# Will this change to a Trainium2 kernel pass its check?

The kernel runs 3 model parts in a row (mamba780, stable3, mt5d) on the 8 cores of one Trainium2 chip. It is written with Tile and Bass and kept as a source tree under src/, which a build step joins into one file. The check builds it, runs it in the instruction-level simulator with the race detector on, and compares the outputs with a reference. The source before the change passes.

## The change

~~~diff
--- a/src/common/stream.py
+++ b/src/common/stream.py
@@ -49,8 +49,8 @@
     def __init__(self, core, region, blocks, per_tile, cols, name):
         self.core, self.per_tile = core, per_tile
         self.tiles = [region.tile([P, per_tile, cols], BF, name=f"{name}{i}") for i in range(blocks // per_tile)]
-    def load(self, src):
-        for i, tile in enumerate(self.tiles):
+    def load(self, src, first=0, last=None):
+        for i, tile in list(enumerate(self.tiles))[first:last]:
             rows = src[i * self.per_tile * P : (i + 1) * self.per_tile * P, :]
             self.core.stream.load(tile, (tile[:], rows_by_block(rows, P)))
     def block(self, k, first, last):
--- /dev/null
+++ b/src/handover.py
@@ -0,0 +1,27 @@
+from src.common.exchange import Exchange
+from src.common.types import BF, CORES
+from src.mt5d import config as t
+from src.stable3 import config as s
+from src.stable3 import oproj
+class Handover:
+    def __init__(self, core, w):
+        self.core, self.w = core, w
+        keep = core.consts.keep
+        self.size = CORES * s.HEADS * s.B
+        self.every = w.late.tile([s.E, self.size + s.PAD], BF, name="s_every")
+        core.nc.vector.memset(self.every[:, self.size :], 0.0)
+        self.x2 = keep.tile([s.B, CORES, s.NEAR], BF, name="x2")
+        self.t_qkv = keep.tile([t.T, 3, CORES, t.COLS], BF, name="t_qkv")
+        mixes = self.every[:, : self.size].rearrange("e (r f) -> e r f", r=CORES)
+        self.exchange = Exchange(core, mixes, self.x2[:], self.t_qkv[:])
+    def mixes(self, own):
+        self.exchange.send(own[:].rearrange("e b n -> e (b n)"))
+        return self.every
+    def near(self, out, x):
+        own = oproj.near(self.core, self.w, self.every, out, x)
+        self.exchange.send(own[:])
+        return self.x2
+    def qkv(self, own):
+        self.exchange.send(own[:], patterns=["R p n f -> S p n R f"])
+        return self.t_qkv[:].rearrange("p n r f -> p n (r f)")
+
--- a/src/mamba780/plan.py
+++ b/src/mamba780/plan.py
@@ -18,9 +18,10 @@
         self._small(core)
         stream.small(core, self.w_dt_rows[:], ins["mamba780_w_dt"].rearrange("(j p) h -> j (p h)", p=P), "sync")
         self.w_pg.load(w_u[:, c.INNER : c.INNER + c.PG])
+        self.w_z.load(ins["mamba780_w_z"], last=1)
         core.pid = nc.partition_id()
         self.w_u.load(stream.columns(w_u, core, 0, c.VAL, c.VAL))
-        self.w_z.load(ins["mamba780_w_z"][:, :])
+        self.w_z.load(ins["mamba780_w_z"], first=1)
         core.stream.load(self.w_o, (self.w_o[:], stream.rows_by_block(ins["mamba780_w_o"][:, :], P)))
     def _small(self, core):
         ins, acts = core.ins, self.acts
--- a/src/mt5d/layer.py
+++ b/src/mt5d/layer.py
@@ -15,16 +15,23 @@
     mixed = attention.Attention(core, w, heads, c.MB, P, ((4, 6), 2, 4), "t_ca").run(scores, value)
     return attention.add_projection(core, w, x, mixed, w.w["co"], SLOTS, 1, "t_x2")
 def mlp_half(core, w, x, far):
+    t, n = w.acts.tile, CORES * c.HB * c.T
+    every_h = t([P, CORES, c.KD * c.MINE], BF, name="t_everyh")
+    every_x = t([P, CORES, c.KD * c.MINE], F32, name="t_everyx")
+    hidden = t([P, n + c.PAD], BF, name="t_everyhid")
+    core.nc.vector.memset(hidden[:, n:], 0.0)
+    rows = core.arena.over("t_wqkv", [c.T, CORES, c.COLS], F32, name="t_everyy")
+    by_sender = hidden[:, :n].rearrange("p (r f) -> p r f", r=CORES)
+    exchange = Exchange(core, every_h[:], every_x[:], by_sender, far.buffer()[:], rows[:])
     h = norm.columns(core, w, x, 2, 1, "t_hm")
-    every = w.acts.tile([P, CORES, c.KD * c.MINE], BF, name="t_everyh")
-    every_x = w.acts.tile([P, CORES, c.KD * c.MINE], F32, name="t_everyx")
-    Exchange(core, every[:], every_x[:]).send(*(s[:].rearrange("p j q -> p (j q)") for s in (h, x)))
+    exchange.send(*(s[:].rearrange("p j q -> p (j q)") for s in (h, x)))
     far.part()
-    hid = mlp.hidden(core, w, every)
-    every = mlp.exchange(core, w, hid)
+    exchange.send(mlp.hidden(core, w, every_h)[:].rearrange("p m t -> p (m t)"))
     far.part()
-    far.send()
-    y = mlp.down(core, w, every)
-    rows = output.residual(core, w, every_x)
-    output.finish(core, w, rows, y)
+    exchange.send(far.own()[:])
+    far.store()
+    y = mlp.down(core, w, hidden)
+    x = output.residual(core, w, every_x)
+    exchange.send(y[:])
+    output.finish(core, w, x, rows)
 
--- a/src/mt5d/mlp.py
+++ b/src/mt5d/mlp.py
@@ -1,4 +1,3 @@
-from src.common.exchange import gather
 from src.common.matmul import chain
 from src.common.types import ACT, ALU, BF, CORES, F32, P
 from src.mt5d import config as c
@@ -15,13 +14,6 @@
     out = t([P, c.HB, c.T], BF, name="t_hid")
     nc.vector.tensor_tensor(out[:], act[:], parts["up"][:], op=ALU.mult)
     return out
-def exchange(core, w, hid):
-    nc, t = core.nc, w.acts.tile
-    n = CORES * c.HB * c.T
-    every = t([P, n + c.PAD], BF, name="t_everyhid")
-    nc.vector.memset(every[:, n:], 0.0)
-    gather(core, every[:, :n].rearrange("p (r f) -> p r f", r=CORES), hid[:].rearrange("p m t -> p (m t)"))
-    return every
 def down(core, w, every):
     nc, t = core.nc, w.acts.tile
     ps = core.arena.bank(6, [P, c.COLS], name="t_yps")
--- a/src/mt5d/output.py
+++ b/src/mt5d/output.py
@@ -1,4 +1,3 @@
-from src.common.exchange import gather
 from src.common.transpose import transpose
 from src.common.types import ALU, BF, CORES, F32, P
 from src.mt5d import config as c
@@ -12,11 +11,9 @@
     out = core.arena.over("t_wcq", [c.T, c.D], F32, name="t_xrows")
     nc.scalar.copy(out[:].rearrange("t (j p) -> t j p", p=P), ps[:])
     return out
-def finish(core, w, rows, y):
-    nc, t = core.nc, w.acts.tile
-    every = core.arena.over("t_wqkv", [c.T, CORES, c.COLS], F32, name="t_everyy")
-    gather(core, every[:], y[:])
-    out = t([c.T, c.D], BF, name="t_out")
-    nc.vector.tensor_tensor(out[:], every[:].rearrange("t r f -> t (r f)"), rows[:], op=ALU.add)
+def finish(core, w, x, every):
+    nc = core.nc
+    out = w.acts.tile([c.T, c.D], BF, name="t_out")
+    nc.vector.tensor_tensor(out[:], every[:].rearrange("t r f -> t (r f)"), x[:], op=ALU.add)
     nc.sync.dma_start(out=core.outs[2][:, :], in_=out[:])
 
--- a/src/mt5d/selfattn.py
+++ b/src/mt5d/selfattn.py
@@ -1,8 +1,7 @@
 from concourse import bass
-from src.common.exchange import gather
 from src.common.matmul import chain
 from src.common.transpose import transpose
-from src.common.types import ALU, BF, CORES, P
+from src.common.types import ALU, BF, P
 from src.mt5d import attention
 from src.mt5d import config as c
 from src.mt5d.blocks import PAIRS
@@ -23,10 +22,7 @@
     chain(nc, ps[:], [(h[:, j, :], w.w["qkv"][:, :, j, :]) for j in range(c.KD)])
     own = t([c.T, 3, c.COLS], BF, name="t_qkvown")
     nc.vector.tensor_copy(own[:], ps[:])
-    every = t([c.T, 3, CORES, c.COLS], BF, name="t_qkv")
-    gather(core, every[:], own[:], "R p n f -> S p n R f")
-    core.stream.hold(every)
-    return every[:].rearrange("p n r f -> p n (r f)")
+    return own
 def run(core, w, rows, x, mask, heads):
     nc, t = core.nc, w.acts.tile
     banks = [core.arena.bank(5 + i, [P, c.KD, c.T], BF, name=f"t_qktps{i}") for i in range(2)]
--- a/src/schedule.py
+++ b/src/schedule.py
@@ -1,5 +1,6 @@
 from src.common.consts import Consts
 from src.common.warm import Warmer
+from src.handover import Handover
 from src.mamba780 import layer as mamba
 from src.mamba780 import outproj as mamba_out
 from src.mamba780 import plan as mamba_plan
@@ -56,6 +57,7 @@
     out = stable_plan.Output(core)
     out.load("near")
     own = qkv.own_scores(core, prod, own)
+    handover = Handover(core, s)
     sc, sm = scores.CacheScores(core, s, kt, spread), softmax.Softmax(core, s)
     mix = values.Mix(core, s, tab, sm.p)
     sc.chunk(CHUNK)
@@ -82,6 +84,7 @@
     t.load_memory()
     t.load_qkv()
     t.load_memory_weights()
+    t.load_square("o")
     mix.group_total(1)
     mix.group_total(2)
     mix.begin(new, v)
@@ -90,19 +93,19 @@
     mix.chunk(5, cached)
     mix.fold(range(3, 5))
     mix.fold(range(5, 6))
-    mixes = oproj.exchange(core, s, mix.finish())
+    mixes = handover.mixes(mix.finish())
     memt = mt5_memory.transposed(core, t)
     keys, vals = mt5_memory.project(core, t, memt)
     mask = mt5_self.causal(core, t)
     h_self, h_cross = Heads(core, t, PAIRS, "t_qself"), Heads(core, t, SLOTS, "t_qcross")
     Warmer(core, 7, "mixes").run(8)
-    x2 = oproj.near(core, s, mixes, out, y0)
+    x2 = handover.near(out, y0)
     stream.hold(x2)
-    t.load_square("o")
+    t.load_square("cq")
     Warmer(core, 7, "x2").run(6)
     h, x0 = mt5_norm.first(core, t, x2)
-    rows = mt5_self.project(core, t, h)
-    t.load_square("cq")
+    rows = handover.qkv(mt5_self.project(core, t, h))
+    stream.hold(handover.t_qkv)
     t.load_square("co")
     t.load_gate_up()
     t.load_down()
--- a/src/stable3/oproj.py
+++ b/src/stable3/oproj.py
@@ -1,16 +1,9 @@
 from concourse import bass
-from src.common.exchange import gather
 from src.common.matmul import chain
 from src.common.types import BF, CORES, P
 from src.stable3 import config as c
 def residual(core, x, first, width):
     return core.consts.shift[:], x[:, bass.ds(core.pid * width + first, width)]
-def exchange(core, w, mixed):
-    n = CORES * c.HEADS * c.B
-    every = w.late.tile([c.E, n + c.PAD], BF, name="s_every")
-    core.nc.vector.memset(every[:, n:], 0.0)
-    gather(core, every[:, :n].rearrange("e (r f) -> e r f", r=CORES), mixed[:].rearrange("e b n -> e (b n)"))
-    return every
 def head(every, h):
     first = h // c.HEADS * c.HEADS * c.B + h % c.HEADS
     return every[:, first : first + c.HEADS * (P - 1) + 1 : c.HEADS]
@@ -20,12 +13,10 @@
     chain(core.nc, ps[:], pairs + [(head(every, h), out.near[:, h, :]) for h in range(c.D // c.E)])
     own = w.late.tile([c.B, c.NEAR], BF, name="s_ynear")
     core.nc.vector.tensor_copy(own[:], ps[: c.B, :])
-    x2 = core.consts.keep.tile([c.B, CORES, c.NEAR], BF, name="x2")
-    gather(core, x2[:], own[:])
-    return x2
+    return own
 class Far:
     def __init__(self, core, w, every, out, x, x2):
-        self.core, self.w, self.every, self.out, self.x, self.x2 = core, w, every, out, x, x2
+        self.core, self.w, self.mixes, self.out, self.x, self.x2 = core, w, every, out, x, x2
         self.done, self.heads = 0, c.D // c.E
     def part(self):
         if self.done == 0:
@@ -33,14 +24,17 @@
             lhsT, rhs = residual(self.core, self.x, c.X2, c.FAR)
             self.core.nc.tensor.matmul(self.ps[:], lhsT=lhsT, rhs=rhs, start=True, stop=False)
         for h in range(self.done, self.done + self.heads // 2):
-            self.core.nc.tensor.matmul(self.ps[:], lhsT=head(self.every, h), rhs=self.out.far[:, h, :], start=False, stop=h == self.heads - 1)
+            self.core.nc.tensor.matmul(self.ps[:], lhsT=head(self.mixes, h), rhs=self.out.far[:, h, :], start=False, stop=h == self.heads - 1)
         self.done += self.heads // 2
-    def send(self):
-        core, late = self.core, self.w.late.tile
-        own = late([c.B, c.FAR], BF, name="s_yfar")
-        core.nc.vector.tensor_copy(own[:], self.ps[: c.B, :])
-        rest = late([c.B, CORES, c.FAR], BF, name="s_rest")
-        gather(core, rest[:], own[:], stream="side")
-        core.nc.sync.dma_start(out=core.outs[1][:, : c.X2], in_=self.x2[:].rearrange("p r f -> p (r f)"))
-        core.nc.sync.dma_start(out=core.outs[1][:, c.X2 :], in_=rest[:].rearrange("p r f -> p (r f)"))
+    def own(self):
+        own = self.w.late.tile([c.B, c.FAR], BF, name="s_yfar")
+        self.core.nc.vector.tensor_copy(own[:], self.ps[: c.B, :])
+        return own
+    def buffer(self):
+        self.every = self.w.late.tile([c.B, CORES, c.FAR], BF, name="s_rest")
+        return self.every
+    def store(self):
+        sync, out = self.core.nc.sync, self.core.outs[1]
+        sync.dma_start(out=out[:, : c.X2], in_=self.x2[:].rearrange("p r f -> p (r f)"))
+        sync.dma_start(out=out[:, c.X2 :], in_=self.every[:].rearrange("p r f -> p (r f)"))
 
~~~

## Review

The diff builds one Exchange in src/handover.py with three outputs and one in mlp_half of src/mt5d/layer.py with five, and passes a patterns argument. Which semaphores, counts and waits does src/common/exchange.py set per buffer and per send?

~~~text
$ cat -n src/common/exchange.py | sed -n '1,70p'
1	from src.common.types import CORES
2	GROUP = [list(range(CORES))]
3	TO_ALL = "R p f -> S p R f"
4	BY_RECEIVER = "R p (S f) -> S p R f"
5	class Exchange:
6	    def __init__(self, core, *outs, stream=None):
7	        self.outs = outs
8	        self.scope = core.tc.collective(replica_groups=GROUP, shared_outs=list(outs), sems=len(outs), stream=stream)
9	        self.cc = self.scope.__enter__()
10	        self.sent = 0
11	    def send(self, *sources, patterns=None):
12	        cc, first = self.cc, self.sent
13	        self.sent += len(sources)
14	        outs, sems = self.outs[first : self.sent], cc.sems[first : self.sent]
15	        patterns = patterns or [TO_ALL] * len(sources)
16	        incs = []
17	        for dst, src, sem, pattern in zip(outs, sources, sems, patterns):
18	            form = {"rearrange" if pattern == BY_RECEIVER else "repeat": pattern}
19	            incs.append(cc.remote_dma_broadcast_einops(dst, src, remote_sem=sem, **form))
20	        for dst, sem, inc in zip(outs, sems, incs):
21	            cc.wait_inc(sem, inc, acquire=[dst])
22	        if self.sent == len(self.outs):
23	            self.scope.__exit__(None, None, None)
24	def gather(core, dst, src, pattern=TO_ALL, stream=None):
25	    Exchange(core, dst, stream=stream).send(src, patterns=[pattern])
~~~

Exchange makes tc.collective at line 8 with one semaphore per output, enters it at line 9, calls wait_inc with acquire of the single destination at line 21 and exits after the last send at line 23. Where do the libraries define collective, wait_inc and the broadcast, which decide the entry barrier, slot release and default stream?

~~~text
$ grep -rnE 'def collective|shared_outs|def wait_inc|def remote_dma_broadcast_einops|class .*Collective' lib/concourse
(library or docs, not printed)
~~~

The search pointed to TileCollectiveContext at lib/concourse/tile.py 603, wait_inc at 727 and the broadcast at 952. From that result: what does the context's contract say about when entry makes peers' buffers safe, and what may happen while the scope is still open?

~~~text
$ cat -n lib/concourse/tile.py | sed -n '603,682p'
(library or docs, not printed)
~~~

The Pool queue carries both the ready signal and the transfers of a collective. Hazards: early landing in memory still used, an inner collective inside an open scope, Pool blocking. From the src/schedule.py hunks: what stands between the Handover construction and its sends?

~~~text
$ cat -n src/schedule.py | sed -n '20,99p'
20	    m = mamba_plan.Weights(core)
21	    m_out = mamba_out.Output(core, m)
22	    s = stable_plan.Weights(core)
23	    for i in range(3):
24	        s.load(i)
25	    kt = stable_keys.Transposer(core)
26	    for i in range(6):
27	        kt.load(i)
28	    s.load_small(core)
29	    t_gains = mt5_plan.Gains(core)
30	    m_out.send(*mamba.front(core, m))
31	    warm = Warmer(core, 0, "fold")
32	    tab = tables.Tables(core, s)
33	    s.small_vectors(core)
34	    t_gains = t_gains.columns(core)
35	    bias = fold.Bias(core, s)
36	    bias.add(0, warm)
37	    fold.weights(core, s, 0, warm)
38	    y0 = m_out.finish()
39	    bias.add(1, warm)
40	    fold.weights(core, s, 1)
41	    bias.add(2, warm)
42	    fold.weights(core, s, 2)
43	    bias.diagonals(m.acts)
44	    bias_rows = bias.rows()
45	    cached = stable_plan.Values(core)
46	    kt.pump(CHUNK)
47	    xn = norm.normalized(core, s, y0)
48	    kt.pump(4, act_only=True, banks=(0, 1, 6, 7))
49	    h = norm.transposed(core, s, xn)
50	    kt.pump(1, act_only=True)
51	    rows, v = qkv.project(core, s, h, bias_rows)
52	    kt.pump(3, act_only=True)
53	    turned, prod, own = qkv.turned(core, s, rows)
54	    kt.pump(4, act_only=True)
55	    spread = scores.spread_queries(core, s, tab, turned, kt)
56	    out = stable_plan.Output(core)
57	    out.load("near")
58	    own = qkv.own_scores(core, prod, own)
59	    sc, sm = scores.CacheScores(core, s, kt, spread), softmax.Softmax(core, s)
60	    mix = values.Mix(core, s, tab, sm.p)
61	    sc.chunk(CHUNK)
62	    sc.chunk(CHUNK)
63	    sm.row_parts(0, sc.out)
64	    sc.chunk()
65	    sm.row_maximum(0, own, 2)
66	    sc.chunk()
67	    sm.exponents(0, sc.out, 3)
68	    sm.row_parts(1, sc.out)
69	    sc.chunk()
70	    sm.row_maximum(1, own, 2)
71	    sc.chunk()
72	    sm.exponents(1, sc.out, 3)
73	    sm.row_parts(2, sc.out)
74	    mix.group_total(0)
75	    mix.chunk(0, cached)
76	    sm.row_maximum(2, own, 2)
77	    for i in range(1, 4):
78	        mix.chunk(i, cached)
79	    sm.exponents(2, sc.out, 3)
80	    new = sm.new_weights(own)
81	    t = mt5_plan.Weights(core, t_gains)
82	    t.load_memory()
83	    t.load_qkv()
84	    t.load_memory_weights()
85	    mix.group_total(1)
86	    mix.group_total(2)
87	    mix.begin(new, v)
88	    mix.fold(range(0, 3))
89	    mix.chunk(4, cached)
90	    mix.chunk(5, cached)
91	    mix.fold(range(3, 5))
92	    mix.fold(range(5, 6))
93	    mixes = oproj.exchange(core, s, mix.finish())
94	    memt = mt5_memory.transposed(core, t)
95	    keys, vals = mt5_memory.project(core, t, memt)
96	    mask = mt5_self.causal(core, t)
97	    h_self, h_cross = Heads(core, t, PAIRS, "t_qself"), Heads(core, t, SLOTS, "t_qcross")
98	    Warmer(core, 7, "mixes").run(8)
99	    x2 = oproj.near(core, s, mixes, out, y0)
~~~

Handover is constructed after line 58, before CacheScores, softmax and Mix; memory collisions there and the t weights made at line 81 stay open. The tiles s_every and s_rest come from w.late, and the Output is stable_plan's. From that: where in src/stable3/plan.py do late and Values lie?

~~~text
$ cat -n src/stable3/plan.py | sed -n '1,75p'
1	from src.common import stream, vectors
2	from src.common.types import BF, F32, P
3	from src.common.vectors import rows_of
4	from src.stable3 import config as c
5	CHUNK = 16
6	class Weights:
7	    def __init__(self, core):
8	        self.core, self.width = core, 3 * c.COLS
9	        region = core.arena.region("wqkv")
10	        self.small = core.arena.region("l2")
11	        self.late = core.arena.region("l2b")
12	        self.tiles, self.at = [], {}
13	        for i, (first, count) in enumerate(c.TILES):
14	            blocks = list(range(first, first + count))
15	            blocks += [k + c.KX for k in blocks if k + c.KX < c.KD]
16	            self.at.update({k: (i, n) for n, k in enumerate(blocks)})
17	            size = len(blocks) * self.width
18	            t = region.tile([P, size + 8], BF, name=f"s_wqkv{i}")
19	            core.nc.vector.memset(t[:, size:], 0.0)
20	            self.tiles.append(t)
21	    def load(self, i):
22	        t, (first, count) = self.tiles[i], c.TILES[i]
23	        parts = []
24	        for j, n in enumerate("qkv"):
25	            src = self.core.ins["stable3_w_" + n]
26	            for at, start in ((0, first),) + (((count, first + c.KX),) if first + c.KX < c.KD else ()):
27	                rows = stream.rows_by_block(src[start * P : (start + count) * P, :], P)
28	                dst = t[:, at * self.width : (at + count) * self.width].rearrange("p (k c) -> p k c", k=count)
29	                parts.append((dst[:, :, j * c.COLS : (j + 1) * c.COLS], rows))
30	        self.core.stream.load(t, *parts)
31	    def blocks_of(self, tile):
32	        return [k for k, (i, _) in self.at.items() if i == tile]
33	    def columns(self, k, first, last):
34	        tile, n = self.at[k]
35	        return self.tiles[tile][:, n * self.width + first : n * self.width + last]
36	    def load_small(self, core):
37	        ins, small = core.ins, core.consts.keep
38	        self.rows = small.tile([2 * c.KD, P], BF, name="s_rows")
39	        for i, n in enumerate(("g_a", "b_a")):
40	            stream.small(core, self.rows[i * c.KD : (i + 1) * c.KD, :], rows_of(ins["stable3_" + n]), "gpsimd")
41	        self.angle_row = small.tile([1, 2 * c.HALF], BF, name="s_anglerow")
42	        for i, n in enumerate(("cos", "sin")):
43	            stream.small(core, self.angle_row[:, i * c.HALF : (i + 1) * c.HALF], ins["stable3_" + n][:, :], "gpsimd")
44	    def small_vectors(self, core):
45	        nc, t = core.nc, self.small.tile
46	        ps = vectors.columns(core, self.rows, 6, "s_rowps")
47	        self.gains, self.gains32 = t([P, 2, c.KD], BF, name="s_gains"), t([P, 2, c.KD], F32, name="s_gains32")
48	        for tile in (self.gains, self.gains32):
49	            nc.vector.tensor_copy(tile[:].rearrange("p i k -> p (i k)"), ps[:])
50	        ps = vectors.on_all_partitions(core, self.angle_row, c.B, 6, "s_angleps")
51	        self.angles = t([c.B, 2, c.HALF], F32, name="s_angles")
52	        nc.vector.tensor_copy(self.angles[:].rearrange("b i e -> b (i e)"), ps[:])
53	def cache_view(cache, first, count):
54	    return cache[first : first + count].rearrange("b h (p s) e -> (h p) b (s e)", s=c.SLO)
55	SLOT = CHUNK * c.SLO * c.E * 2
56	class Keys:
57	    def __init__(self, core):
58	        self.core, self.at = core, core.arena.region("kt").at
59	        self.raw = []
60	        for i in range(c.B // CHUNK):
61	            t = core.arena.place(self.at + (i + 1) * SLOT, [P, CHUNK, c.SLO * c.E], BF, f"s_kin{i}")
62	            self.raw.append(t)
63	    def load(self, i):
64	        t = self.raw[i]
65	        self.core.stream.load(t, (t[:], cache_view(self.core.ins["stable3_k_past"], i * CHUNK, CHUNK)))
66	    def transposed_chunk(self, i):
67	        return self.core.arena.place(self.at + i * SLOT, [P, CHUNK // 2 * c.BLOCKS, P], BF, f"s_kt{i}")
68	class Values:
69	    def __init__(self, core):
70	        region = core.arena.region("vc")
71	        self.chunks = []
72	        for i in range(c.B // CHUNK):
73	            if i == c.B // CHUNK - 1:
74	                region = core.arena.region("vlast")
75	            t = region.tile([P, CHUNK, c.SLO * c.E], BF, name=f"s_v{i}")
~~~

The tile x2 and the moved t_qkv come from core.consts.keep, and t_everyy is placed over t_wqkv by core.arena.over. From those names in the diff: which places create regions, so that lifetimes and overlap can be worked out?

~~~text
$ grep -rnE 'Arena|Region|arena\.|region\(|def (tile|over|bank|close|top|low)|keep|\.late|\.free|release' src
src/main.py:2:from src.common.arena import Arena
src/main.py:30:def tile_stack_mamba780_stable3_mt5d_kernel(tc, ins, outs):
src/main.py:33:        core = Core(tc, ins, outs, Arena(sbuf, psum))
src/stable3/norm.py:26:        ps = core.arena.bank(bank, [P, blocks, P], BF, name=f"s_xt{bank}")
src/stable3/values.py:10:        nc, t, parts = core.nc, w.late.tile, len(c.PARTS)
src/stable3/values.py:14:        self.total = core.arena.bank(5, [P, c.B, c.HEADS], name="s_lps")
src/stable3/values.py:16:        self.folded = core.arena.over("s_qspread", [P, c.PAIRS, parts, c.HEADS], BF, name="s_pv")
src/stable3/values.py:23:        core, nc, t, parts = self.core, self.core.nc, self.w.late.tile, len(c.PARTS)
src/stable3/values.py:32:        self.sums = core.arena.bank(0, [P, c.PAIRS, 2, c.HEADS], name="s_ops")
src/stable3/values.py:39:        ps = core.arena.bank((4, 7, 2)[i % 3], [P, PAIRS_A_CHUNK, parts, c.HEADS], name=f"s_pvps{i}")
src/stable3/tables.py:23:        ps = core.arena.bank(7, [P, c.BLOCKS, c.E], BF, name="s_foldps")
src/stable3/plan.py:9:        region = core.arena.region("wqkv")
src/stable3/plan.py:10:        self.small = core.arena.region("l2")
src/stable3/plan.py:11:        self.late = core.arena.region("l2b")
src/stable3/plan.py:37:        ins, small = core.ins, core.consts.keep
src/stable3/plan.py:58:        self.core, self.at = core, core.arena.region("kt").at
src/stable3/plan.py:61:            t = core.arena.place(self.at + (i + 1) * SLOT, [P, CHUNK, c.SLO * c.E], BF, f"s_kin{i}")
src/stable3/plan.py:67:        return self.core.arena.place(self.at + i * SLOT, [P, CHUNK // 2 * c.BLOCKS, P], BF, f"s_kt{i}")
src/stable3/plan.py:70:        region = core.arena.region("vc")
src/stable3/plan.py:74:                region = core.arena.region("vlast")
src/stable3/plan.py:84:        region = core.arena.region("so")
src/stable3/fold.py:10:        self.ps = core.arena.bank(3, [P, BLOCKS], name="s_biasps")
src/stable3/fold.py:32:        ps = core.arena.bank(4, [c.B, 2, 512], name="s_biasrowps")
src/stable3/scores.py:12:        ps = core.arena.bank(2 + k % 3, [P, c.PAIRS, 2, c.HEADS], name=f"s_qsps{k}")
src/stable3/scores.py:31:            self.ps = self.core.arena.bank(5 + bank, [P, PAIRS_A_BANK, c.COMBOS, c.HEADS], name=f"s_sps{bank}")
src/stable3/softmax.py:21:        ps = self.core.arena.bank(bank, [c.B, c.HEADS, c.SHI], name=f"s_maxps{g}")
src/stable3/softmax.py:29:        ps = core.arena.bank(bank, [P, GROUP], name=f"s_maxrow{g}")
src/stable3/qkv.py:8:    ps = core.arena.bank(4, [c.B, 2, 512], name="s_qkvps")
src/stable3/qkv.py:33:    ps = core.arena.bank(6, [c.E, c.HEADS, c.B], BF, name="s_qtps")
src/stable3/oproj.py:10:    every = w.late.tile([c.E, n + c.PAD], BF, name="s_every")
src/stable3/oproj.py:18:    ps = core.arena.bank(5, [P, c.NEAR], name="s_nearps")
src/stable3/oproj.py:21:    own = w.late.tile([c.B, c.NEAR], BF, name="s_ynear")
src/stable3/oproj.py:23:    x2 = core.consts.keep.tile([c.B, CORES, c.NEAR], BF, name="x2")
src/stable3/oproj.py:32:            self.ps = self.core.arena.bank(0, [P, c.FAR], name="s_farps")
src/stable3/oproj.py:39:        core, late = self.core, self.w.late.tile
src/stable3/keys.py:25:            ps = self.core.arena.bank(banks[self.done % len(banks)], [P, PER_BANK, P], BF, name=f"s_ktps{self.done}")
src/mamba780/mix.py:7:    ps = core.arena.bank(6, [P, c.T], name="m_linkps")
src/mamba780/mix.py:14:    ps = core.arena.bank(2, [P, c.VB, P], BF, name="m_valps")
src/mamba780/mix.py:31:    ps = core.arena.bank(3, [P, c.VB, c.T], name="m_mixps")
src/mamba780/mix.py:50:    total = core.arena.bank(2, [P, 1], name="m_sqps")
(96 lines in all)
~~~

Late is region l2b, small is l2, the key tiles sit at kt and values at vc and vlast; offsets are not in those lines. The second search showed Arena in src/common/arena.py, imported by src/main.py, and src/stable3/plan.py line 84 with region so. What table of region bases does the arena use, and what do over and place check?

~~~text
$ cat -n src/common/arena.py | sed -n '1,60p'
1	from src.common.types import BF, BYTES, F32
2	BANK = 2048
3	SBUF_PLAN = {
4	    "kt": (0, 71_680),
5	    "vc": (71_680, 51_200),
6	    "vlast": (61_440, 10_240),
7	    "l1": (71_680, 51_200),
8	    "wqkv": (122_880, 38_496),
9	    "so": (122_880, 20_480),
10	    "l2b": (143_360, 17_920),
11	    "mw": (161_376, 33_952),
12	    "l2": (161_376, 33_952),
13	    "keep": (195_328, 17_248),
14	    "tw": (0, 61_440),
15	    "tm": (71_680, 51_200),
16	    "l3": (161_376, 33_952),
17	}
18	def size_of(shape, dtype):
19	    need = BYTES[dtype]
20	    for n in shape[1:]:
21	        need *= n
22	    return -(-need // 32) * 32
23	class Region:
24	    def __init__(self, arena, name):
25	        self.arena, self.name = arena, name
26	        self.at, self.size = SBUF_PLAN[name]
27	        self.end = self.at + self.size
28	    def tile(self, shape, dtype=BF, name=None):
29	        need = size_of(shape, dtype)
30	        assert self.at + need <= self.end, f"region {self.name} is full at {name}: {need} > {self.end - self.at}"
31	        offset, self.at = self.at, self.at + need
32	        return self.arena.place(offset, shape, dtype, name)
33	class Arena:
34	    def __init__(self, sbuf, psum):
35	        self.sbuf, self.psum = sbuf, psum
36	        self.places = {}
37	    def region(self, name):
38	        return Region(self, name)
39	    def place(self, offset, shape, dtype, name):
40	        self.places[name] = (offset, size_of(shape, dtype))
41	        return self.sbuf.tile(list(shape), dtype, offset=offset, name=name)
42	    def over(self, old, shape, dtype=BF, name=None):
43	        at, size = self.places[old]
44	        assert size_of(shape, dtype) <= size, f"{name} does not fit over {old}"
45	        return self.place(at, shape, dtype, name)
46	    def bank(self, first, shape, dtype=F32, name=None):
47	        return self.psum.tile(list(shape), dtype, offset=first * BANK, name=name)
~~~

The table shows l2b at 143360 over wqkv (122880 to 161376), keep at 195328 with 17248 bytes, tw at 0 over kt, and l3 over l2. The over method checks size alone. The diff moves load_square("o") before the mixes and t_qkv into keep: where does src/mt5d/plan.py, imported by schedule's mt5_plan, place the square weights, t_wqkv and t_wcq?

~~~text
$ cat -n src/mt5d/plan.py | sed -n '1,80p'
1	from src.common import stream, vectors
2	from src.common.types import BF, CORES, P
3	from src.mt5d import config as c
4	class Gains:
5	    def __init__(self, core):
6	        self.rows = core.consts.keep.tile([3 * c.KD, P], BF, name="t_rows")
7	        for i, n in enumerate(("g_a", "g_c", "g_m")):
8	            stream.small(core, self.rows[i * c.KD : (i + 1) * c.KD, :], vectors.rows_of(core.ins["mt5d_" + n]), "gpsimd")
9	    def columns(self, core):
10	        ps = vectors.columns(core, self.rows, 6, "t_rowps")
11	        out = core.consts.keep.tile([P, 3, c.KD], BF, name="t_gains")
12	        core.nc.vector.tensor_copy(out[:].rearrange("p i j -> p (i j)"), ps[:])
13	        return out
14	class Weights:
15	    def __init__(self, core, gains):
16	        self.core = core
17	        self.region, self.mem_side = core.arena.region("tw"), core.arena.region("tm")
18	        self.acts = core.arena.region("l3")
19	        self.w = {}
20	        self.gains = gains
21	    def load_qkv(self):
22	        w = self.w["qkv"] = self.region.tile([P, 3, c.KD, c.COLS], BF, name="t_wqkv")
23	        parts = [(w[:, i, :, :], stream.rows_by_block(self._dram(n), P)) for i, n in enumerate("qkv")]
24	        self.core.stream.load(w, *parts)
25	    def load_memory(self):
26	        load = self.core.stream.load
27	        self.mem = self.region.tile([P, c.MB, c.D], BF, name="t_mem")
28	        load(self.mem, (self.mem[:], self.core.ins["mt5d_mem"].rearrange("(p m) d -> p m d", m=c.MB)))
29	    def load_memory_weights(self):
30	        load = self.core.stream.load
31	        for n in ("ck", "cv"):
32	            w = self.w[n] = self.region.tile([P, c.KD, c.SLOT], BF, name="t_w" + n)
33	            load(w, (w[:], stream.rows_by_block(self._dram(n), P)))
34	    def load_square(self, n):
35	        if n == "co":
36	            w = self.w[n] = self.region.tile([c.SLOT, CORES * c.D], BF, name="t_wco")
37	            src = stream.rows_by_block(self._dram(n), c.SLOT)
38	            self.core.stream.load(w, (w[:].rearrange("p (j c) -> p j c", j=CORES), src))
39	            return
40	        size = c.KD * c.D
41	        w = self.region.tile([P, size + c.PAD], BF, name="t_w" + n)
42	        if n == "cq":
43	            self.core.nc.gpsimd.memset(w[:, size:], 0.0)
44	        self.w[n] = w
45	        dst = w[:, :size].rearrange("p (j c) -> p j c", j=c.KD)
46	        self.core.stream.load(w, (dst, stream.rows_by_block(self._dram(n), P)))
47	    def load_gate_up(self):
48	        load = self.core.stream.load
49	        for n in ("gate", "up"):
50	            w = self.w[n] = self.region.tile([P, c.KD, c.HID], BF, name="t_w" + n)
51	            load(w, (w[:], stream.rows_by_block(self._dram(n), P)))
52	    def load_down(self):
53	        load = self.core.stream.load
54	        w = self.w["down"] = self.region.tile([P, CORES * c.HB, c.COLS], BF, name="t_wdown")
55	        load(w, (w[:], stream.rows_by_block(self._dram("down"), P)))
56	    def _dram(self, n):
57	        return self.core.ins["mt5d_w_" + n][:, :]
~~~

t_wo now writes before the last mix chunks, whose s_pv lies over s_qspread. Hazards: t_wo over a live stable3 tile, keep overflow, inner collectives. What are the sizes, and where is s_qspread placed?

~~~text
$ grep -rnE '^(B|T|D|E|KD|MB|HEADS|COLS|NEAR|FAR|SLOT|SLO|PAD|HB|PAIRS|PARTS|HALF|CORES|P|X2|MINE|MEM)[, ].*=|"s_qspread"|"s_p"|"s_scores"' src
src/stable3/config.py:2:B = 96
src/stable3/config.py:4:D = 2560
src/stable3/config.py:6:HEADS = 32 // CORES
src/stable3/config.py:7:E = 80
src/stable3/config.py:8:COLS = HEADS * E
src/stable3/config.py:9:KD = 20
src/stable3/config.py:12:HALF = 10
src/stable3/config.py:13:SLO = 4
src/stable3/config.py:15:PAIRS = B // 2
src/stable3/config.py:20:NEAR = 96
src/stable3/config.py:21:FAR = 224
src/stable3/config.py:22:X2 = CORES * NEAR
src/stable3/config.py:23:PAD = 128
src/stable3/config.py:26:PARTS = [(k, combo) for k in range(BLOCKS) for combo in combos(k)]
src/stable3/values.py:16:        self.folded = core.arena.over("s_qspread", [P, c.PAIRS, parts, c.HEADS], BF, name="s_pv")
src/stable3/plan.py:55:SLOT = CHUNK * c.SLO * c.E * 2
src/stable3/scores.py:8:    out = w.small.tile([P, len(c.PARTS), c.PAIRS, c.HEADS], BF, name="s_qspread")
src/stable3/softmax.py:9:        self.p = t([P, c.HEADS, c.B * c.SLO], BF, name="s_p")
src/mamba780/config.py:2:T = 128
src/mamba780/config.py:3:D = 1536
src/mamba780/config.py:4:KD = D // P
src/mamba780/config.py:5:HEADS = 48 // CORES
src/mamba780/config.py:6:E = 64
src/mamba780/config.py:15:COLS = D // CORES
src/mamba780/conv.py:4:PAD = c.TAPS - 1
src/common/warm.py:2:COLS = 512
src/common/types.py:9:P = 128
src/common/types.py:10:CORES = 8
src/mt5d/config.py:2:T = 96
src/mt5d/config.py:3:MINE = T // CORES
src/mt5d/config.py:4:D = 768
src/mt5d/config.py:5:KD = D // P
src/mt5d/config.py:6:HEADS = 12
src/mt5d/config.py:7:E = 64
src/mt5d/config.py:10:MEM = 640
src/mt5d/config.py:11:MB = MEM // P
src/mt5d/config.py:12:SLOT = D // CORES
src/mt5d/config.py:14:PAD = 32
src/mt5d/config.py:16:HB = HID // P
src/mt5d/config.py:17:COLS = D // CORES
(41 lines in all)
~~~

s_qspread is in small (l2 from 161376), while t_wo ends at 13440 + 9280 = 22720 by the printed sizes (7680 + 3456 + 2 x 1152 ahead), so s_pv is not under t_wo. Keep must take t_qkv at 3 x 8 x 96 x 2 = 4608 bytes more. Which tiles lie in keep, and which collectives exist in src/?

~~~text
$ grep -rnE 'keep|small\.tile|gather\(|Exchange\(|stream=|block_collective|\.hold\(|ident|y0' src
src/stable3/norm.py:6:def normalized(core, w, y0):
src/stable3/norm.py:7:    nc, t = core.nc, w.small.tile
src/stable3/norm.py:8:    flat = y0[:, : c.D - c.TWICE]
src/stable3/norm.py:24:    h = w.small.tile([P, c.KX, c.B], BF, name="s_h")
src/stable3/layer.py:3:    y0 = core.live["y0"]
src/stable3/layer.py:5:    x = oproj.doubled(core, w, y0)
src/stable3/layer.py:6:    h = norm.transposed(core, w, norm.normalized(core, w, y0))
src/stable3/values.py:26:            nc.vector.tensor_scalar(diag[:, n, :], core.consts.ident[: c.B, : c.B], new[:, n : n + 1], None, op0=ALU.mult)
src/stable3/tables.py:6:        nc, ident, small = core.nc, core.consts.ident, w.small
src/stable3/tables.py:7:        grid = small.tile([P, c.BLOCKS, c.COMBOS], F32, name="s_grid")
src/stable3/tables.py:15:        self.holds = small.tile([P, len(c.PARTS)], F32, name="s_holds")
src/stable3/tables.py:19:        self.spread = small.tile([c.E, c.COMBOS, c.E], BF, name="s_spread")
src/stable3/tables.py:20:        nc.gpsimd.tensor_copy(self.spread[:], ident[: c.E, : c.E].unsqueeze(1).to_broadcast([c.E, c.COMBOS, c.E]))
src/stable3/tables.py:21:        self.fold = small.tile([P, c.BLOCKS, P], BF, name="s_fold")
src/stable3/plan.py:37:        ins, small = core.ins, core.consts.keep
src/stable3/plan.py:38:        self.rows = small.tile([2 * c.KD, P], BF, name="s_rows")
src/stable3/plan.py:41:        self.angle_row = small.tile([1, 2 * c.HALF], BF, name="s_anglerow")
src/stable3/plan.py:45:        nc, t = core.nc, self.small.tile
src/stable3/fold.py:19:        nc, ident = self.core.nc, self.core.consts.ident
src/stable3/fold.py:27:        eye = ident[:BLOCK, :BLOCK].unsqueeze(1).to_broadcast(shape)
src/stable3/fold.py:33:        rows = self.w.small.tile([c.B, WIDTH], F32, name="s_biasrows")
src/stable3/scores.py:8:    out = w.small.tile([P, len(c.PARTS), c.PAIRS, c.HEADS], BF, name="s_qspread")
src/stable3/scores.py:25:        self.out = w.small.tile([P, c.B * c.SLO], F32, name="s_s")
src/stable3/softmax.py:7:        t = w.small.tile
src/stable3/softmax.py:23:        nc.tensor.matmul(flat, lhsT=self.part[:, bs], rhs=self.core.consts.ident32[:], start=True, stop=True)
src/stable3/softmax.py:30:        nc.tensor.transpose(ps[:], self.wide[bs, :, :].rearrange("b n s -> b (n s)"), core.consts.ident32[bs, bs])
src/stable3/qkv.py:7:    nc, t = core.nc, w.small.tile
src/stable3/qkv.py:19:    nc, t, half = core.nc, w.small.tile, c.HALF
src/stable3/oproj.py:12:    gather(core, every[:, :n].rearrange("e (r f) -> e r f", r=CORES), mixed[:].rearrange("e b n -> e (b n)"))
src/stable3/oproj.py:23:    x2 = core.consts.keep.tile([c.B, CORES, c.NEAR], BF, name="x2")
src/stable3/oproj.py:24:    gather(core, x2[:], own[:])
src/stable3/oproj.py:43:        gather(core, rest[:], own[:], stream="side")
src/mamba780/conv.py:11:            core.nc.vector.tensor_scalar(out[m, j], core.consts.ident[:], taps[:, j, m : m + 1], None, op0=ALU.mult)
src/mamba780/outproj.py:14:        self.y0 = core.consts.keep.tile([P, c.D + c.TWICE], BF, name="y0")
src/mamba780/outproj.py:15:        self.exchange = Exchange(core, self.every[:], self.y0[:, : c.D].rearrange("p (r f) -> p r f", r=CORES))
src/mamba780/outproj.py:30:        core, w, every, y0 = self.core, self.w, self.every, self.y0
src/mamba780/outproj.py:36:        chain(nc, ps[:], [(core.consts.ident[:], every[:, k, : c.COLS]) for k in range(CORES)])
src/mamba780/outproj.py:41:        nc.gpsimd.dma_start(out=core.outs[0][:, :], in_=y0[:, : c.D])
src/mamba780/outproj.py:42:        nc.gpsimd.tensor_copy(y0[:, c.D :], y0[:, : c.TWICE])
src/mamba780/outproj.py:43:        return y0
(78 lines in all)
~~~

The capped result printed keep tiles s_rows, s_anglerow, y0 and x2 and, outside src/mt5d, three gathers plus one Exchange; the list was cut. Whether another collective runs inside the open Handover scope, and whether keep fits, stay open. Which gathers, Exchanges and holds does all of src/ have, and which remaining tiles does keep hold?

~~~text
$ grep -rnE 'keep\.tile|keep = |self\.keep|"keep"|gather\(|Exchange\(|collective|def hold|\.hold\(|name="(ident|shift|ones|c_|warm|zero|eye)|exchange\(' src
src/stable3/oproj.py:8:def exchange(core, w, mixed):
src/stable3/oproj.py:12:    gather(core, every[:, :n].rearrange("e (r f) -> e r f", r=CORES), mixed[:].rearrange("e b n -> e (b n)"))
src/stable3/oproj.py:23:    x2 = core.consts.keep.tile([c.B, CORES, c.NEAR], BF, name="x2")
src/stable3/oproj.py:24:    gather(core, x2[:], own[:])
src/stable3/oproj.py:43:        gather(core, rest[:], own[:], stream="side")
src/mamba780/outproj.py:14:        self.y0 = core.consts.keep.tile([P, c.D + c.TWICE], BF, name="y0")
src/mamba780/outproj.py:15:        self.exchange = Exchange(core, self.every[:], self.y0[:, : c.D].rearrange("p (r f) -> p r f", r=CORES))
src/schedule.py:93:    mixes = oproj.exchange(core, s, mix.finish())
src/schedule.py:100:    stream.hold(x2)
src/schedule.py:112:    keys, vals = mt5_memory.exchange(core, t, keys, vals)
src/common/warm.py:6:        self.out = core.arena.bank(bank, [P, COLS], F32, name="warm_" + name)
src/common/arena.py:13:    "keep": (195_328, 17_248),
src/common/stream.py:45:    def hold(self, tile):
src/common/consts.py:7:        nc, keep = core.nc, core.arena.region("keep")
src/common/consts.py:8:        self.keep = keep
src/common/consts.py:9:        self.ident = keep.tile([P, P], BF, name="ident")
src/common/consts.py:10:        self.ident32 = keep.tile([P, P], F32, name="ident32")
src/common/consts.py:13:        self.shift = keep.tile([P, P], BF, name="shift")
src/common/consts.py:18:        self.zeros = keep.tile([P, 512], BF, name="zeros")
src/common/consts.py:20:        self._eps = keep.tile([P, len(EPS)], F32, name="eps")
src/common/consts.py:23:        self.ones32 = keep.tile([P, P], F32, name="ones32")
src/common/consts.py:24:        self.ones = keep.tile([P, P], BF, name="ones")
src/common/consts.py:27:        self.upto = keep.tile([P, P], F32, name="upto")
src/common/consts.py:28:        self.upto_bf = keep.tile([P, P], BF, name="upto_bf")
src/common/exchange.py:8:        self.scope = core.tc.collective(replica_groups=GROUP, shared_outs=list(outs), sems=len(outs), stream=stream)
src/common/exchange.py:24:def gather(core, dst, src, pattern=TO_ALL, stream=None):
src/common/exchange.py:25:    Exchange(core, dst, stream=stream).send(src, patterns=[pattern])
src/mt5d/selfattn.py:27:    gather(core, every[:], own[:], "R p n f -> S p n R f")
src/mt5d/selfattn.py:28:    core.stream.hold(every)
src/mt5d/output.py:18:    gather(core, every[:], y[:])
src/mt5d/layer.py:21:    Exchange(core, every[:], every_x[:]).send(*(s[:].rearrange("p j q -> p (j q)") for s in (h, x)))
src/mt5d/layer.py:24:    every = mlp.exchange(core, w, hid)
src/mt5d/mlp.py:18:def exchange(core, w, hid):
src/mt5d/mlp.py:23:    gather(core, every[:, :n].rearrange("p (r f) -> p r f", r=CORES), hid[:].rearrange("p m t -> p (m t)"))
src/mt5d/plan.py:6:        self.rows = core.consts.keep.tile([3 * c.KD, P], BF, name="t_rows")
src/mt5d/plan.py:11:        out = core.consts.keep.tile([P, 3, c.KD], BF, name="t_gains")
src/mt5d/memory.py:27:def exchange(core, w, keys, values):
src/mt5d/memory.py:33:    Exchange(core, every_k[:], by_sender, stream="side").send(keys[:], values[:].rearrange("p m f -> p (m f)"))
~~~

The list shows memory.exchange (schedule line 112, stream side) outside the Handover sends, and keep's constants sum to 3616 bytes by printed shapes. Still open from the diff: t_everyy now sits over t_wqkv from the start of mlp_half. Which tiles overlay t_wqkv, and where do Far, mlp_half and the late tiles stand?

~~~text
$ grep -rnE '\.over\(|mlp_half|Far\(|\.late|w\["qkv"\]|TWICE =|sc\.chunk|late\(\[|far\)|hold\(' src
src/stable3/config.py:5:TWICE = 1024
src/stable3/values.py:10:        nc, t, parts = core.nc, w.late.tile, len(c.PARTS)
src/stable3/values.py:16:        self.folded = core.arena.over("s_qspread", [P, c.PAIRS, parts, c.HEADS], BF, name="s_pv")
src/stable3/values.py:23:        core, nc, t, parts = self.core, self.core.nc, self.w.late.tile, len(c.PARTS)
src/stable3/plan.py:11:        self.late = core.arena.region("l2b")
src/stable3/oproj.py:10:    every = w.late.tile([c.E, n + c.PAD], BF, name="s_every")
src/stable3/oproj.py:21:    own = w.late.tile([c.B, c.NEAR], BF, name="s_ynear")
src/stable3/oproj.py:39:        core, late = self.core, self.w.late.tile
src/stable3/oproj.py:40:        own = late([c.B, c.FAR], BF, name="s_yfar")
src/stable3/oproj.py:42:        rest = late([c.B, CORES, c.FAR], BF, name="s_rest")
src/mamba780/config.py:16:TWICE = 1024
src/schedule.py:61:    sc.chunk(CHUNK)
src/schedule.py:62:    sc.chunk(CHUNK)
src/schedule.py:64:    sc.chunk()
src/schedule.py:66:    sc.chunk()
src/schedule.py:69:    sc.chunk()
src/schedule.py:71:    sc.chunk()
src/schedule.py:100:    stream.hold(x2)
src/schedule.py:114:    mt5.mlp_half(core, t, xc, oproj.Far(core, s, mixes, out, y0, x2))
src/common/stream.py:45:    def hold(self, tile):
src/mt5d/selfattn.py:23:    chain(nc, ps[:], [(h[:, j, :], w.w["qkv"][:, :, j, :]) for j in range(c.KD)])
src/mt5d/selfattn.py:28:    core.stream.hold(every)
src/mt5d/output.py:7:    by_block = core.arena.over("t_wo", [P, c.KD, CORES, c.MINE], F32, name="t_everyxj")
src/mt5d/output.py:12:    out = core.arena.over("t_wcq", [c.T, c.D], F32, name="t_xrows")
src/mt5d/output.py:17:    every = core.arena.over("t_wqkv", [c.T, CORES, c.COLS], F32, name="t_everyy")
src/mt5d/layer.py:17:def mlp_half(core, w, x, far):
src/mt5d/plan.py:22:        w = self.w["qkv"] = self.region.tile([P, 3, c.KD, c.COLS], BF, name="t_wqkv")
~~~

The last list shows one user each of t_wqkv's weights (src/mt5d/selfattn.py line 23) and of its overlay (src/mt5d/output.py line 17), and mlp_half with Far at schedule line 114. The collective ring's size and the bodies of hold and of the Stream loads were not read and stay open. Does the changed kernel pass the check?

## Verdict

1. The change: Handover opens one scope with three outputs after schedule line 58, mlp_half one with five; t_wo, t_wcq and one tile of w_z load earlier. Before, each gather had its own ready signal after its source was made.
2. Early landing: s_every starts l2b (143360), over s_wqkv; the projection stands at line 51, before the entry. x2 and t_qkv get fresh bytes in keep.
3. Keep: constants 3616, y0 5120, rows and gains 256 + 64 + 256 + 64, x2 1536, t_qkv 4608 sum to 15520 of 17248.
4. t_wo: 13440 to 22720 lies over key slots of 10240; the six score chunks end at line 71, before line 84. s_pv lies in l2.
5. t_everyy: t_wqkv is read in selfattn line 23, before mlp_half at line 114; no other overlay of it exists.
6. Counts: each output has its own semaphore (exchange.py lines 8 to 20), so a fast peer's later send cannot meet an earlier wait. The memory exchange (side, line 112) falls between the two scopes.
7. The weightiest risk is the early ready signal on Pool; no cycle is seen. Open: the ring's size against five slots, the body of hold, and the stream's queue order; these likely hold.

Forecast: passes.

## The check

~~~text
tile_stack_mamba780_stable3_mt5d.py: 45 modules, 1683 lines
Relative error of output 0 in the simulator: 4.538e-03
Relative error of output 1 in the simulator: 5.563e-03
Relative error of output 2 in the simulator: 8.384e-03
1 passed
~~~

## What the pass rests on

The run passed with relative errors of 4.538e-03, 5.563e-03 and 8.384e-03; those lines do not show why. Exchange takes one slot per output at line 14, the candidate for the deciding safeguard. From line 21: what does the docstring of wait_inc in lib/concourse/tile.py, line 727 in the earlier search, say about several waits on one slot?

~~~text
$ cat -n lib/concourse/tile.py | sed -n '727,800p'
(library or docs, not printed)
~~~

By those lines a wait on a slot (not a kept semaphore) announces what the slot will gain, and without block_collective its marker executes nothing. Each Handover send has its own slot at src/common/exchange.py line 14. Does giving Handover's three sends one slot, and leaving the two- and five-output Exchanges alone, break the check?

Line 14 of src/common/exchange.py gives each output its own slot, and the one entry signal no longer separates the three sends of Handover. A peer that has received all the mixes may send its x2 part while another peer's mixes are still on the way to this core. With one shared slot that x2 increment can complete the count of the mixes wait, so readers of s_every may start before all its parts have landed. The race detector should likely name a semaphore race at the waits of Handover.

~~~diff
--- a/src/common/exchange.py
+++ b/src/common/exchange.py
@@ -11,7 +11,8 @@
     def send(self, *sources, patterns=None):
         cc, first = self.cc, self.sent
         self.sent += len(sources)
-        outs, sems = self.outs[first : self.sent], cc.sems[first : self.sent]
+        outs = self.outs[first : self.sent]
+        sems = cc.sems[:1] if len(self.outs) == 3 else cc.sems[first : self.sent]
         patterns = patterns or [TO_ALL] * len(sources)
         incs = []
         for dst, src, sem, pattern in zip(outs, sources, sems, patterns):
~~~

The build should succeed, and the run likely ends with SemaphoreRace, because increments of the x2 send can meet the wait for the mixes on the shared slot of the Handover scope.

~~~text
tile_stack_mamba780_stable3_mt5d.py: 45 modules, 1684 lines
E   concourse.bass_interp.WorkerRaceCondition: Worker process crashed during simulation: 1 (exit code 1), 2 (exit code 1), 3 (exit code 1), 4 (exit code 1), 5 (exit code 1), 6 (exit code 1), 7 (exit code 1), 8 (exit code 1)
E   Worker 1 raised bass_rust.SemaphoreRace: core 3 (I-2273) increments semaphore 109:collective_2_88 from 18 to 20 and is ordered neither after PE (I-5665)'s wait for it >= 16 nor after core 4 (I-2110) (incremented it to 2), core 2 (I-2110) (incremented it to 4), core 0 (I-2110) (incremented it to 6), core 6 (I-2110) (incremented it to 8), core 1 (I-2110) (incremented it to 10), core 7 (I-2110) (incremented it to 12), core 3 (I-2110) (incremented it to 14), core 5 (I-2110) (incremented it to 16), which that wait counted: on hardware it may land first and be what that wait saw instead.
E   (The other workers' errors are in this exception's `raised`, and on stderr.)
1 failed
~~~

## Why

Handover opens one Exchange for s_every, x2 and t_qkv, and line 14 of src/common/exchange.py gives each of its three sends its own slot of cc.sems. The changed kernel passed. With that line altered so that the three sends shared a slot, the run ended in SemaphoreRace: core 3's increment from 18 to 20 was ordered neither after PE's wait for at least 16 nor after the eight increments that this wait counted. The increment is likely the x2 send and the wait that for the mixes; the message names no tile. The runs do not isolate the early entry, the placement of s_every over s_wqkv, or the earlier load of t_wo.

In these runs, sends within one Exchange held with a slot for each output, and failed when Handover's three sends shared one.

Read before the verdict: src/common/exchange.py:1-70, lib/concourse/tile.py:603-682, src/schedule.py:20-99, src/stable3/plan.py:1-75, src/common/arena.py:1-60, src/mt5d/plan.py:1-80.
